# Will this change to a Trainium2 kernel pass its check?

The kernel runs 3 model parts in a row (aimv2, helium, llama1b) on the 8 cores of one Trainium2 chip. It is written with Tile and Bass and kept as a source tree under src/, which a build step joins into one file. The check builds it, runs it in the instruction-level simulator with the race detector on, and compares the outputs with a reference. The source before the change passes.

## The change

~~~diff
--- a/src/aimv2/front.py
+++ b/src/aimv2/front.py
@@ -1,13 +1,13 @@
 from src.aimv2 import attend, norm, qkv
 from src.common import pe
 def run(nc, A, L, W, R):
-    norm.gains(nc, A, L, W)
-    pe.warm(nc, A, L, 9)
+    pe.warm(nc, A, L, 13)
     factors = [norm.factor(nc, A, L, W, i) for i in range(4)]
     turned, hT = {}, {}
     def turn(i):
         turned[i] = norm.turn(nc, A, L, W, R, i, norm.rows(nc, A, L, i, factors[i]))
     turn(0)
+    norm.gains(nc, A, L, W)
     pe.warm(nc, A, L, 2)
     turn(1)
     hT[0] = norm.gain(nc, A, L, R, 0, turned[0])
--- a/src/aimv2/loads.py
+++ b/src/aimv2/loads.py
@@ -7,7 +7,7 @@
     x, ident = ins["aimv2_x"], slice(0, 128)
     W.load("consts", table[:, ident], part=A["consts"][:, ident], key="ident", queue=nc.scalar)
     for i in range(4):
-        W.load("a_x", x[config.rows_of(i):config.rows_of(i) + 128, :], part=A["a_x"][:, i, :], key=("a_x", i))
+        W.load("a_x", x[config.rows_of(i):config.rows_of(i) + 128, :], part=A["a_x"][:, i, :], key=("a_x", i), queue=nc.scalar if i % 2 else None)
     for c, g in enumerate(("aimv2_g_a", "aimv2_g_m")):
         W.load("a_g2", ins[g][:].rearrange("(p k) -> p k", k=8), part=A["a_g2"][:, c, :], key=("a_g2", c), queue=nc.scalar)
     for name in ("k", "q", "v"):
--- a/src/aimv2/mlp.py
+++ b/src/aimv2/mlp.py
@@ -22,11 +22,11 @@
         L.dve.last(A[f"a_hid{c}"], A[f"a_sil{c}"])
         L.act.last(A[f"a_sil{c}"])
         L.pe.last(A[f"a_hmT{c}"])
-def down(nc, A, L, R, name):
+def down(nc, A, L, R, name, banks):
     c, first, count = config.PARTS[name]
     w = config.PIECES[c][1]
     n = 64 // w
-    for j in range(count // n):
+    for j in banks:
         bank = R.take(nc.tensor)
         for i in range(n):
             last = pe.group(nc, A.f32(bank)[:, i * 8 * w:(i + 1) * 8 * w],
@@ -34,5 +34,5 @@
         at = L.pe.up(last)
         out = A[f"a_yp{name}"][:, :, j * n:(j + 1) * n, :].rearrange("p s c t -> p c s t")
         evac.leave(nc, A, L, R, "dve" if j % 2 else "act", bank, at, out, A.f32(bank).rearrange("p (c s t) -> p c s t", c=n, s=8))
-    L.ends(A, act=f"a_yp{name}", dve=f"a_yp{name}")
+        L.ends(A, **{"dve" if j % 2 else "act": f"a_yp{name}"})
 
--- a/src/aimv2/stages.py
+++ b/src/aimv2/stages.py
@@ -41,14 +41,13 @@
         L.ends(A, pe="a_wo a_mixS a_sq ones consts", act="a_xrT a_x1 a_sq a_rs eps", dve="a_xrT a_x1 a_xg a_g a_rs")
     for c in range(3):
         K.X.move(K.A[f"a_hmT{c}"][:, :, :, :], K.A[f"a_hm{c}"][:, :, :], repeat="R p k t -> S p R k t")
-    K.resume("last", h_loads.raw("v"), h_loads.output(0, 1, 2))
     with K.section("helium_fold_q") as (nc, A, L, W, R):
         fold.gains(nc, A, L, W)
         fold.chunks(nc, A, L, W, "q", range(6))
         L.ends(A, dve="h_g2 h_g")
         angles.turn(nc, A, L, R)
         pe.warm(nc, A, L, 20)
-def up(K, c, folds):
+def up(K, c, folds, *more):
     with K.section(f"aimv2_up{c}") as (nc, A, L, W, R):
         if c == 2:
             nc.scalar.preload_act_table_set("silu_and_others")
@@ -56,18 +55,23 @@
             hidden.up(nc, A, L, R, c, m)
             for name, ks in folds[m]:
                 fold.chunks(nc, A, L, W, name, ks)
+            if m == 0 and more:
+                L.pe.hold(nc.sync, 1)
+                for load in more:
+                    load(nc, A, W, K.ins)
         if c:
             nc.scalar.preload_act_table_set(norms.TABLES)
         L.ends(A, pe="a_wg a_wu")
-def down(K, name, folds=()):
+def down(K, name, banks=(0, 1), folds=()):
     c, _, count = config.PARTS[name]
     with K.section(f"aimv2_down{name}") as (nc, A, L, W, R):
-        hidden.down(nc, A, L, R, name)
+        hidden.down(nc, A, L, R, name, banks)
         for what, ks in folds:
             fold.chunks(nc, A, L, W, what, ks)
         L.ends(A, pe=f"a_wd a_hid{c}")
-    K.X.move(K.A[f"a_rp{name}"][:, :, :, :], K.A[f"a_yp{name}"][:, :, :, :].rearrange("p s k t -> p (s k t)"), "parts",
-             rearrange="R p (S k t) -> S p R k t", sizes=dict(R=8, S=8, k=count, t=config.PIECES[c][1]))
+    if banks[-1] == 1:
+        K.X.move(K.A[f"a_rp{name}"][:, :, :, :], K.A[f"a_yp{name}"][:, :, :, :].rearrange("p s k t -> p (s k t)"), "parts",
+                 rearrange="R p (S k t) -> S p R k t", sizes=dict(R=8, S=8, k=count, t=config.PIECES[c][1]))
 def close(K, c):
     names = [name for name, (piece, _, _) in config.PARTS.items() if piece == c]
     with K.section(f"aimv2_close{c}") as (nc, A, L, W, R):
--- a/src/common/norms.py
+++ b/src/common/norms.py
@@ -4,14 +4,14 @@
 TABLES = "natural_log_exp_and_others"
 EPS = {1e-5: 0, 1e-6: 1}
 def constants(nc, A, L):
+    L.dve.hold(nc.tensor, L.dve.up(nc.vector.memset(A["zeros"][:, :], 0.0)))
+    L.dve.last(A["zeros"])
     for value, c in EPS.items():
         L.pool.up(nc.gpsimd.memset(A["eps"][:, c:c + 1], value))
     L.pool.up(nc.gpsimd.memset(A["ones"][:, :], 1.0))
-    L.pool.up(nc.gpsimd.memset(A["zeros"][:, :], 0.0))
     L.pool.up(nc.gpsimd.memset(A["row1"][:, :], 1.0))
-    L.pool.last(A["eps"], A["ones"], A["zeros"], A["row1"])
+    L.pool.last(A["eps"], A["ones"], A["row1"])
     L.pool.hold(nc.scalar, L.pool.n)
-    L.pool.hold(nc.tensor, L.pool.n)
 def root(nc, A, L, sums, out, n, eps):
     rows = sums.shape[0]
     a = L.act.up(nc.scalar.activation(out=out, in_=sums, func=ACT.Ln, scale=1.0 / n, bias=A["eps"][0:rows, EPS[eps]:EPS[eps] + 1]))
--- a/src/helium/qkv.py
+++ b/src/helium/qkv.py
@@ -10,27 +10,26 @@
         out = A.f32(bank)[:, c * w:(c + 1) * w].rearrange("p (i r t) -> p r i t", r=8, t=16)
         last = pe.group(nc, out, ((A[name][:, k, at:at + 128], y[:, :, k, :].rearrange("p r (i t) -> p r i t", t=16)) for k in range(8)))
     return bank, L.pe.up(last)
-def first(nc, A, L, R, part):
-    cs = rope.tables(nc, A, L, R, part, rope.factors(nc, A, L, R, part))
+def factors(nc, A, L, R, part):
+    rope.tables(nc, A, L, R, part, rope.factors(nc, A, L, R, part))
+    L.ends(A, dve=f"h_csT h_csr{part} h_rs{part}")
+def keys(nc, A, L, R, part):
     bank, n = product(nc, A, L, R, part, 0)
-    L.dve.hold(nc.vector, cs)
-    d = rope.products(nc, A, L, part, bank, n, 0, 2)
+    rope.products(nc, A, L, part, bank, n, 0, 2)
     R.free(bank, L.dve)
-    L.ends(A, pe="h_fq h_fk", dve=f"h_csT h_csr{part}")
-    return d
-def second(nc, A, L, R, part, d=0):
+    L.ends(A, pe=f"a_yT{part} h_fq h_fk", dve=f"h_csr{part} h_qc{part}")
+def values(nc, A, L, R, part):
     w = 128 * (1 + part)
     bank, n = product(nc, A, L, R, part, 2)
-    rope.sums(nc, A, L, R, part, 0, 2, d)
-    L.dve.hold(nc.vector, d)
-    d = rope.products(nc, A, L, part, bank, n, 2, 3)
-    v = A[f"h_vb{part}"][:, :]
-    n = L.dve.up(nc.vector.tensor_tensor(out=v, in0=A.f32(bank)[:, w:2 * w], in1=A[f"h_rs{part}"][:, :], op=ALU.mult))
+    rope.products(nc, A, L, part, bank, n, 2, 3)
+    L.dve.up(nc.vector.tensor_tensor(out=A[f"h_vb{part}"][:, :], in0=A.f32(bank)[:, w:2 * w], in1=A[f"h_rs{part}"][:, :], op=ALU.mult))
     R.free(bank, L.dve)
-    rope.sums(nc, A, L, R, part, 2, 3, d)
-    L.dve.hold(nc.tensor, n)
+    L.ends(A, pe=f"a_yT{part} h_fq h_fv", dve=f"h_rs{part} h_csr{part} h_qc{part} h_vb{part}")
+def sums(nc, A, L, R, part):
+    v = A[f"h_vb{part}"]
+    for a, b in ((0, 2), (2, 3)):
+        rope.sums(nc, A, L, R, part, a, b, 0)
     evac.turned(nc, A, L, R, "act", [v[:, i * 128:(i + 1) * 128] for i in range(1 + part)], consts.get(A, "ident"),
                 128, 128, A["h_v"][:, part:2 * part + 1, :], "p (i e) -> p i e", e=128)
-    L.ends(A, pe=f"a_yT{part} h_fq h_fv h_qc{part} h_vb{part} consts", act="h_qr h_v",
-           dve=f"h_rs{part} h_csr{part} h_qc{part} h_vb{part}")
+    L.ends(A, pe=f"h_qc{part} h_vb{part} consts", act="h_qr h_v")
 
--- a/src/helium/stages.py
+++ b/src/helium/stages.py
@@ -6,16 +6,18 @@
     with K.section("helium_scout") as (nc, A, L, W, R):
         scouting.run(nc, A, L, R)
     K.X.move(K.A["h_scoutA"][:, :, :, :], K.A["h_scout"][:, :, :], repeat="R p h t -> S p R h t")
-def project(K, p):
-    with K.section(f"helium_qkv{p}") as (nc, A, L, W, R):
-        qkv.second(nc, A, L, R, p, qkv.first(nc, A, L, R, p))
-def project_first(K):
-    with K.section("helium_kq1") as (nc, A, L, W, R):
-        qkv.first(nc, A, L, R, 1)
-        L.ends(A, pe="a_yT1", dve="h_rs1 h_qc1")
-def project_second(K):
-    with K.section("helium_qv1") as (nc, A, L, W, R):
-        qkv.second(nc, A, L, R, 1)
+def factors(K, p):
+    with K.section(f"helium_factors{p}") as (nc, A, L, W, R):
+        qkv.factors(nc, A, L, R, p)
+def keys(K, p):
+    with K.section(f"helium_keys{p}") as (nc, A, L, W, R):
+        qkv.keys(nc, A, L, R, p)
+def values(K, p):
+    with K.section(f"helium_values{p}") as (nc, A, L, W, R):
+        qkv.values(nc, A, L, R, p)
+def sums(K, p):
+    with K.section(f"helium_sums{p}") as (nc, A, L, W, R):
+        qkv.sums(nc, A, L, R, p)
 def touch(K):
     with K.section("helium_touch") as (nc, A, L, W, R):
         scouting.touch(nc, A, L)
--- a/src/llama1b/project.py
+++ b/src/llama1b/project.py
@@ -13,16 +13,18 @@
     L.dve.up(nc.vector.tensor_reduce(out=A["l_s16"][:, :], in_=A["l_sq"][:, :, :].rearrange("p j b -> p b j"), axis=X, op=ALU.add))
     L.ends(A, act="h_x3A l_sq", dve="h_x3A l_h l_g l_sq l_s16")
 def run(nc, A, L, R):
-    other = R.take(nc.tensor)
+    bank, other = R.keep(R.take(nc.tensor)), R.take(nc.tensor)
+    def product(name, first, width):
+        return pe.group(nc, A.f32(bank)[0:16, first:first + width], ((A["l_h"][:, j, :], A[name][:, j, :]) for j in range(16)))
+    product("l_wk", 256, 64)
+    product("l_wv", 320, 64)
     ss = A.f32(other)[0:16, 0:1]
     n = L.pe.up(nc.tensor.matmul(ss, A["l_s16"][:, :], A["l_ones"][:, :], start=True, stop=True))
+    L.pe.up(product("l_wq", 0, 256))
     L.pe.hold(nc.scalar, n)
-    n = norms.root(nc, A, L, ss, A["l_rs"][:, :], 2048, config.EPS)
+    norms.root(nc, A, L, ss, A["l_rs"][:, :], 2048, config.EPS)
     R.free(other, L.act)
-    bank = R.take(nc.tensor)
-    for name, cols in (("l_wk", slice(256, 320)), ("l_wv", slice(320, 384)), ("l_wq", slice(0, 256))):
-        last = pe.group(nc, A.f32(bank)[0:16, cols], ((A["l_h"][:, j, :], A[name][:, j, :]) for j in range(16)))
-    q = L.pe.up(last)
+    L.pe.last(A.banks[bank])
     L.ends(A, pe="l_h l_wq l_wk l_wv l_s16 l_ones", act="l_rs eps")
-    return bank, q, n
+    return bank
 
--- a/src/llama1b/rope.py
+++ b/src/llama1b/rope.py
@@ -2,9 +2,7 @@
 from src.common import consts, evac
 from src.llama1b import config
 ALU = mybir.AluOpType
-def turn(nc, A, L, R, bank, q, rs):
-    L.pe.hold(nc.vector, q)
-    L.act.hold(nc.vector, rs)
+def turn(nc, A, L, R, bank):
     psum, a, b = A.f32(bank)[0:16, :], A["l_a"], A["l_b"]
     x = psum[:, 0:320].rearrange("p (h c e) -> p h c e", h=5, c=2)
     def table(name, c):
--- a/src/llama1b/stages.py
+++ b/src/llama1b/stages.py
@@ -22,7 +22,10 @@
         L.dve.hold(nc.gpsimd, 1)
 def project(K):
     with K.section("llama1b_project") as (nc, A, L, W, R):
-        rope.turn(nc, A, L, R, *projections.run(nc, A, L, R))
+        K.held = projections.run(nc, A, L, R)
+def turn(K):
+    with K.section("llama1b_rope") as (nc, A, L, W, R):
+        rope.turn(nc, A, L, R, K.held)
 def place(K):
     with K.section("llama1b_place") as (nc, A, L, W, R):
         rope.place(nc, A, L, R)
--- a/src/schedule.py
+++ b/src/schedule.py
@@ -13,66 +13,76 @@
     with K.exchanges():
         aimv2.attention(K)
         aimv2.output(K)
-        aimv2.up(K, 0, ((("q", (6,)),), (("q", (7,)),), (("k", (0, 1)),)))
-        aimv2.down(K, "0", (("k", (2, 3)),))
+        aimv2.up(K, 0, ((("q", (6,)),), (("q", (7,)),), (("k", (0, 1)),)), h_loads.raw("v"), h_loads.output(0, 1, 2))
+        aimv2.down(K, "0", folds=(("k", (2, 3)),))
         K.resume("parts", h_loads.output(3), l_loads.weights("k", "v"))
         aimv2.up(K, 1, ((("k", (4, 5, 6)),), (("k", (7,)), ("v", (0, 1))), (("v", (2, 3, 4)),)))
         aimv2.close(K, 0)
-        aimv2.down(K, "10")
+        aimv2.down(K, "10", (0,))
         aimv2.factor(K, 0)
-        aimv2.down(K, "11", (("v", (5, 6, 7)),))
+        aimv2.down(K, "10", (1,))
+        aimv2.down(K, "11", folds=(("v", (5, 6, 7)),))
         helium.touch(K)
         K.resume("parts", l_loads.weights("q"))
         aimv2.up(K, 2, ((), (), ()))
         helium.scout(K)
         aimv2.close(K, 1)
-        aimv2.down(K, "2")
+        aimv2.down(K, "2", (0,))
         aimv2.factor(K, 1)
+        aimv2.down(K, "2", (1,))
         llama.tables(K)
         helium.residual(K, (0,))
         helium.answer(K)
         K.resume("last", l_loads.cache("K"), l_loads.cache("V"), l_loads.output)
-        helium.project(K, 0)
+        helium.factors(K, 0)
+        helium.keys(K, 0)
+        helium.values(K, 0)
+        helium.factors(K, 1)
+        helium.sums(K, 0)
+        helium.keys(K, 1)
         helium.scores(K, 0)
+        helium.values(K, 1)
+        llama.gain(K)
+        llama.project(K)
         helium.divide(K, 0)
         helium.turn_weights(K, 0)
         helium.mix(K, 0)
-        helium.project_first(K)
-        llama.gain(K)
+        llama.turn(K)
+        llama.pairs(K, "K", (0,))
+        llama.keys(K, range(0, 4))
+        helium.sums(K, 1)
+        llama.place(K)
+        llama.pairs(K, "K", (1,))
+        llama.keys(K, range(4, 8))
+        llama.scores(K)
+        helium.scores(K, 1)
         helium.send(K, 0)
-        llama.project(K)
-        helium.project_second(K)
-        llama.pairs(K, "K")
-        llama.keys(K, range(0, 8))
-        llama.place(K)
-        llama.scores(K)
-        for i in (1, 2):
-            helium.scores(K, i)
+        llama.exponents(K)
         helium.divide(K, 1)
+        helium.scores(K, 2)
+        llama.divide(K)
         helium.turn_weights(K, 1)
-        llama.exponents(K)
-        helium.divide(K, 2)
-        llama.pairs(K, "V", (0,))
-        llama.divide(K)
+        llama.turn_weights(K)
         helium.mix(K, 1)
         helium.send(K, 1)
+        for c in (0, 1):
+            llama.pairs(K, "V", (c,))
+        helium.divide(K, 2)
+        llama.mix(K)
         helium.turn_weights(K, 2)
-        llama.turn_weights(K)
-        llama.pairs(K, "V", (1,))
         helium.mix(K, 2)
         helium.send(K, 2)
-        llama.mix(K)
+        llama.output(K)
+        helium.residual(K, (1, 2))
+        helium.output(K, 0)
+        store_block(K, outs, 0, 2)
         aimv2.close(K, 2)
-        helium.residual(K, (1, 2))
-        llama.output(K)
-        helium.output(K, 0)
         aimv2.rows(K)
         for c in range(3):
             aimv2.result(K, c)
         for i in range(4):
             rows = slice(i * 128, (i + 1) * 128)
             store(K, outs[0][rows, :], K.A["a_y0A"][:, i, :])
-        store_block(K, outs, 0, 2)
         helium.output(K, 1)
         helium.output(K, 2)
         store_block(K, outs, 1)
~~~

## Review

The diff moves norm.gains behind turn(0) in src/aimv2/front.py and moves the memset of zeros from the Pool engine to DVE in src/common/norms.py. Which lines of src define or use gains, zeros, the a_g2 tile and the a_g tile that the front section depends on?

~~~text
$ grep -rnE 'gains\(|"zeros"|a_g2|"a_g"|a_g\b|norms\.constants|constants\(' src
src/aimv2/stages.py:14:        norms.constants(nc, A, L)
src/aimv2/stages.py:15:        cache.constants(nc, A, L)
src/aimv2/stages.py:41:        L.ends(A, pe="a_wo a_mixS a_sq ones consts", act="a_xrT a_x1 a_sq a_rs eps", dve="a_xrT a_x1 a_xg a_g a_rs")
src/aimv2/stages.py:46:        fold.gains(nc, A, L, W)
src/aimv2/norm.py:5:def gains(nc, A, L, W):
src/aimv2/norm.py:6:    W.hold(nc.vector, ("a_g2", 0), ("a_g2", 1))
src/aimv2/norm.py:7:    L.dve.up(nc.vector.tensor_copy(out=A["a_g"][:, :, :], in_=A["a_g2"][:, :, :]))
src/aimv2/norm.py:8:    L.dve.last(A["a_g2"])
src/aimv2/norm.py:33:                                             in1=A["a_g"][:, 0, ks].unsqueeze(2).to_broadcast((128, 4, 128)), op=ALU.mult))
src/aimv2/output.py:26:    L.dve.up(nc.vector.tensor_tensor(out=A["a_xg"][:, ks, :], in0=x1, in1=A["a_g"][:, 1, ks].unsqueeze(2).to_broadcast((128, 4, 64)),
src/aimv2/front.py:4:    norm.gains(nc, A, L, W)
src/aimv2/front.py:52:           dve="a_x a_g a_ss a_hs a_hT a_kT a_p a_pT a_stat")
src/aimv2/plan.py:4:    ("a_x", (128, 4, 1024), BF), ("a_xr", (64, 1024), BF), ("a_g2", (128, 2, 8), BF), ("a_g", (128, 2, 8), F32),
src/aimv2/loads.py:12:        W.load("a_g2", ins[g][:].rearrange("(p k) -> p k", k=8), part=A["a_g2"][:, c, :], key=("a_g2", c), queue=nc.scalar)
src/common/consts.py:12:TENSORS = [("consts", (128, TOTAL), BF), ("pick", (128, PICK), BF), ("ones", (128, 128), BF), ("zeros", (128, 128), BF),
src/common/pe.py:12:    zeros = A["zeros"]
src/common/norms.py:6:def constants(nc, A, L):
src/common/norms.py:10:    L.pool.up(nc.gpsimd.memset(A["zeros"][:, :], 0.0))
src/common/norms.py:12:    L.pool.last(A["eps"], A["ones"], A["zeros"], A["row1"])
src/llama1b/stages.py:18:        cache.gains(nc, A, L, R)
src/llama1b/cache.py:2:def constants(nc, A, L):
src/llama1b/cache.py:13:def gains(nc, A, L, R):
src/helium/fold.py:5:def gains(nc, A, L, W):
~~~

The grep placed the definition of gains at src/aimv2/norm.py line 5 with its W.hold on nc.vector, and a reader of a_g at line 33. What waits does norm.turn, norm.factor and norm.gain carry, and does any of them order the a_g write before its read once gains runs after turn(0)?

~~~text
$ cat -n src/aimv2/norm.py | sed -n '1,45p'
1	from concourse import mybir
2	from src.aimv2 import config
3	from src.common import consts, norms, pe
4	ALU = mybir.AluOpType
5	def gains(nc, A, L, W):
6	    W.hold(nc.vector, ("a_g2", 0), ("a_g2", 1))
7	    L.dve.up(nc.vector.tensor_copy(out=A["a_g"][:, :, :], in_=A["a_g2"][:, :, :]))
8	    L.dve.last(A["a_g2"])
9	def factor(nc, A, L, W, i):
10	    ss = A["a_ss"][:, i:i + 1]
11	    W.hold(nc.scalar, ("a_x", i))
12	    L.act.hold(nc.scalar, norms.square_sum(nc, L, A["a_x"][:, i, :], A["a_junk"][:, :], ss))
13	    return norms.root(nc, A, L, ss, A["a_ss"][:, 4 + i:5 + i], 1024, config.EPS)
14	def rows(nc, A, L, i, at):
15	    L.act.hold(nc.vector, at)
16	    return norms.scale_rows(nc, L, A["a_hs"][:, i, :], A["a_x"][:, i, :], A["a_ss"][:, 4 + i:5 + i])
17	def turn(nc, A, L, W, R, i, at):
18	    W.hold(nc.tensor, "ident")
19	    L.dve.hold(nc.tensor, at)
20	    banks = []
21	    for g in range(2):
22	        bank = R.take(nc.tensor)
23	        last = pe.turn(nc, [A.f32(bank)[:, k * 128:(k + 1) * 128] for k in range(4)],
24	                       [A["a_hs"][:, i, 4 * g + k::8] for k in range(4)], consts.get(A, "ident"))
25	        banks.append((bank, L.pe.up(last)))
26	    return banks
27	def gain(nc, A, L, R, i, banks):
28	    for g, (bank, at) in enumerate(banks):
29	        L.pe.hold(nc.vector, at)
30	        ks = slice(4 * g, 4 * g + 4)
31	        n = L.dve.up(nc.vector.tensor_tensor(out=A["a_hT"][:, ks, i * 128:(i + 1) * 128],
32	                                             in0=A.f32(bank).rearrange("p (k t) -> p k t", k=4),
33	                                             in1=A["a_g"][:, 0, ks].unsqueeze(2).to_broadcast((128, 4, 128)), op=ALU.mult))
34	        R.free(bank, L.dve)
35	    return n
~~~

The diff has calls such as L.ends, L.dve.up, L.pool.hold, R.take and K.X.move whose meaning bears on the hazards. Which files and lines of src define these methods?

~~~text
$ grep -rnE '^ *(class|def) ' src/common
src/common/kit.py:4:class Kit:
src/common/kit.py:5:    def __init__(self, tc, ins, tables, received):
src/common/kit.py:14:    def exchanges(self):
src/common/kit.py:18:    def warm(self, count):
src/common/kit.py:21:    def resume(self, group, *loads):
src/common/kit.py:29:    def section(self, name):
src/common/arena.py:4:def width(shape, dtype):
src/common/arena.py:9:class Arena:
src/common/arena.py:10:    def __init__(self, nc):
src/common/arena.py:13:    def place(self, name, shape, dtype=BF):
src/common/arena.py:18:    def plan(self, *tables):
src/common/arena.py:30:    def __getitem__(self, name):
src/common/arena.py:32:    def f32(self, b):
src/common/arena.py:34:    def bf16(self, b):
src/common/stream.py:1:class Stream:
src/common/stream.py:2:    def __init__(self, nc, A, lanes):
src/common/stream.py:5:    def open(self):
src/common/stream.py:8:    def load(self, name, src, part=None, key=None, queue=None):
src/common/stream.py:22:    def hold(self, engine, *keys):
src/common/lanes.py:2:class Lane:
src/common/lanes.py:3:    def __init__(self, home, name):
src/common/lanes.py:5:    def up(self, ins, by=1):
src/common/lanes.py:9:    def hold(self, engine, n):
src/common/lanes.py:13:    def last(self, *tensors):
src/common/lanes.py:15:class Lanes:
src/common/lanes.py:16:    def __init__(self, tc, loads):
src/common/lanes.py:20:    def engine(self, nc, on):
src/common/lanes.py:22:    def ends(self, A, **names):
src/common/lanes.py:27:    def section(self, name):
src/common/evac.py:4:def copy(nc, L, on, out, in_, scale=1.0):
src/common/evac.py:9:def leave(nc, A, L, R, on, bank, at, out, in_, scale=1.0):
src/common/evac.py:15:def product(nc, A, L, R, on, pairs, rows, columns, out):
src/common/evac.py:19:def turned(nc, A, L, R, on, blocks, ident, rows, width, out, view=None, **sizes):
src/common/consts.py:14:def table():
src/common/consts.py:17:    def at(name):
src/common/consts.py:31:def get(arena, name, rows=128):
src/common/consts.py:34:def feature(arena, m):
src/common/ring.py:1:class Ring:
src/common/ring.py:2:    def __init__(self, A, banks):
src/common/ring.py:4:    def open(self):
(64 lines in all)
~~~

norm.py line 33 reads a_g on nc.vector after line 29, a wait on the PE lane alone, and line 7 writes a_g on nc.vector with no later wait of its own. What do Lane.hold, Lane.last, Lanes.ends and Lanes.section in src/common/lanes.py clear, count and order between the end of one section and the start of the next?

~~~text
$ cat -n src/common/lanes.py | sed -n '1,60p'
1	from contextlib import contextmanager
2	class Lane:
3	    def __init__(self, home, name):
4	        self.home, self.sem, self.n, self.seen = home, home.tc.alloc_semaphore(name), 0, {}
5	    def up(self, ins, by=1):
6	        ins.then_inc(self.sem, by)
7	        self.n += by
8	        return self.n
9	    def hold(self, engine, n):
10	        if n > self.seen.get(engine.engine, 0):
11	            engine.wait_ge(self.sem, n)
12	            self.seen[engine.engine] = n
13	    def last(self, *tensors):
14	        self.home.done.setdefault((self.sem, self.n), []).extend(t[:] for t in tensors)
15	class Lanes:
16	    def __init__(self, tc, loads):
17	        self.tc, self.done = tc, None
18	        self.pe, self.act, self.dve, self.pool = (Lane(self, n) for n in ("pe", "act", "dve", "pool"))
19	        self.loads = [Lane(self, f"load{i}") for i in range(loads)]
20	    def engine(self, nc, on):
21	        return (nc.vector, self.dve) if on == "dve" else (nc.scalar, self.act)
22	    def ends(self, A, **names):
23	        for lane, text in names.items():
24	            if text:
25	                getattr(self, lane).last(*(A[name] for name in text.split()))
26	    @contextmanager
27	    def section(self, name):
28	        lanes = [self.pe, self.act, self.dve, self.pool, *self.loads]
29	        for lane in lanes:
30	            lane.n, lane.seen = 0, {}
31	        self.done = {}
32	        with self.tc.tile_critical(name=name, done=self.done):
33	            yield
34	            for lane in lanes:
35	                if lane.n:
36	                    self.done.setdefault((lane.sem, lane.n), [])
37	        self.done = None
~~~

src/common/lanes.py lines 28 to 37 restart all lane counts per section and hand done to tile_critical; lines 13 to 14 name tiles against one count. The diff moves loads of raw v and output from K.resume into aimv2.up behind L.pe.hold(nc.sync, 1). What does Kit.resume in src/common/kit.py order before such loads, and how does K.section build W and R?

~~~text
$ cat -n src/common/kit.py | sed -n '1,50p'
1	from contextlib import contextmanager
2	from concourse.mybir import EngineType as E
3	from src.common import arena, consts, exchange, lanes, pe, ring, stream
4	class Kit:
5	    def __init__(self, tc, ins, tables, received):
6	        self.tc, self.nc, self.ins, self.received = tc, tc.nc, ins, received
7	        self.A = arena.Arena(self.nc)
8	        self.A.plan(*tables)
9	        self.table = self.nc.inline_tensor(consts.table(), "consts")
10	        self.L = lanes.Lanes(tc, 12)
11	        self.W, self.R = stream.Stream(self.nc, self.A, self.L), ring.Ring(self.A, range(7))
12	        self.X, self.pid, self.held = None, None, None
13	    @contextmanager
14	    def exchanges(self):
15	        ordered = {E.PE, E.DVE, E.Pool, E.SP}
16	        with self.tc.manual_schedule(engines=ordered), exchange.opened(self.tc, [self.A[n][:] for n in self.received], 28) as self.X:
17	            yield
18	    def warm(self, count):
19	        with self.section("warm") as (nc, A, L, W, R):
20	            pe.warm(nc, A, L, count)
21	    def resume(self, group, *loads):
22	        self.X.settle(group)
23	        with self.section("resume") as (nc, A, L, W, R):
24	            L.pool.hold(nc.sync, L.pool.up(nc.gpsimd.memset(A["tick"][:, :], 0.0)))
25	            L.pool.last(A["tick"])
26	            for load in loads:
27	                load(nc, A, W, self.ins)
28	    @contextmanager
29	    def section(self, name):
30	        with self.L.section(name):
31	            self.W.open()
32	            self.R.open()
33	            self.A.ready.clear()
34	            yield self.nc, self.A, self.L, self.W, self.R
~~~

The diff drops L.dve.hold(nc.vector, cs) and L.dve.hold(nc.vector, d) in src/helium/qkv.py and L.act.hold(nc.vector, rs) in src/llama1b/rope.py, and separates h_qc and h_vb products from their sums. Which lines of src/helium read or write these tiles, and with which holds?

~~~text
$ grep -rnE '\.hold\(|h_qc|h_vb|h_csr|h_rs|h_csT|l_rs|h_raw|R\.(take|free|keep)|self\.(free|held|keep|queue)|def (take|free|keep)' src/helium
src/helium/stages.py:15:        L.ends(A, pe="a_yT1", dve="h_rs1 h_qc1")
src/helium/angles.py:3:    W.hold(nc.gpsimd, ("h_cs", 0), ("h_cs", 1))
src/helium/angles.py:9:                    consts.get(A, "ident"), 128, 128, A["h_csT"][:, c, :].rearrange("p (t i) -> p i t", i=3), "p (i t) -> p i t", i=3)
src/helium/angles.py:11:    L.act.last(A["h_csT"])
src/helium/output.py:5:    bank, y, at = R.take(nc.tensor), A[f"a_yT{min(i, 1)}"], 16 * max(i - 1, 0)
src/helium/output.py:13:    bank = R.take(nc.tensor)
src/helium/output.py:17:    L.pe.hold(nc.vector, L.pe.up(last))
src/helium/output.py:19:    R.free(bank, L.dve)
src/helium/output.py:23:    bank = R.take(nc.tensor)
src/helium/rope.py:5:    w, bank = 128 * (1 + part), R.take(nc.tensor)
src/helium/rope.py:15:    L.pe.hold(nc.vector, n)
src/helium/rope.py:17:        out=A[f"h_csr{part}"][:, :, here], in0=A["h_csT"][:, :, first + here.start:first + here.stop],
src/helium/rope.py:19:    L.dve.up(nc.vector.tensor_copy(out=A[f"h_rs{part}"][:, here], in_=rs))
src/helium/rope.py:20:    R.free(bank, L.dve)
src/helium/rope.py:24:    L.pe.hold(nc.vector, at)
src/helium/rope.py:27:        out=A[f"h_qc{part}"][:, :, a:b, :], in0=x.unsqueeze(1).to_broadcast((128, 2, b - a, w)),
src/helium/rope.py:28:        in1=A[f"h_csr{part}"][:, :, :].unsqueeze(2).to_broadcast((128, 2, b - a, w)), op=ALU.mult))
src/helium/rope.py:30:    w, bank = 128 * (1 + part), R.take(nc.tensor)
src/helium/rope.py:31:    L.dve.hold(nc.tensor, at)
src/helium/rope.py:33:    x = A[f"h_qc{part}"]
src/helium/plan.py:6:    ("h_cs", (128, 2, 3, 64), BF), ("h_cs2", (128, 2, 3, 64, 2), BF), ("h_csT", (128, 2, 384), BF),
src/helium/plan.py:14:    TENSORS += [(f"h_rs{_p}", (128, _n), F32), (f"h_csr{_p}", (128, 2, _n), F32), (f"h_qc{_p}", (128, 2, 3, _n), BF), (f"h_vb{_p}", (128, _n), BF)]
src/helium/scout.py:6:    y, banks = A["a_yT0"], [R.take(nc.tensor) for _ in range(2)]
src/helium/scout.py:19:    L.pe.hold(nc.vector, at[0])
src/helium/scout.py:20:    L.dve.hold(nc.vector, n)
src/helium/scout.py:21:    x, cs = A.f32(banks[0]), A["h_csr0"]
src/helium/scout.py:28:    R.free(banks[0], L.dve)
src/helium/scout.py:29:    L.pe.hold(nc.vector, at[1])
src/helium/scout.py:30:    L.dve.hold(nc.vector, n)
src/helium/scout.py:31:    v = L.dve.up(nc.vector.tensor_tensor(out=A["s_vb"][:, :], in0=A.f32(banks[1])[:, 0:32], in1=A["h_rs0"][:, 0:32], op=ALU.mult))
src/helium/scout.py:32:    R.free(banks[1], L.dve)
src/helium/scout.py:33:    bank = R.take(nc.tensor)
src/helium/scout.py:35:    L.dve.hold(nc.tensor, n)
src/helium/scout.py:37:    L.dve.hold(nc.tensor, v)
src/helium/scout.py:42:    at[0].hold(nc.tensor, at[1])
src/helium/scout.py:43:    bank = R.take(nc.tensor)
src/helium/scout.py:46:    L.pe.hold(nc.vector, n)
src/helium/scout.py:50:    R.free(bank, L.act)
src/helium/scout.py:51:    L.act.hold(nc.vector, n)
src/helium/scout.py:53:    L.dve.hold(nc.tensor, softmax.weigh(nc, L, p[:, :], st[:, 2:3]))
(63 lines in all)
~~~

The helium grep showed waits of nc.vector on its own lane at src/helium/scout.py lines 20 and 30, like the wait the diff drops in qkv.first; kit.py line 22 makes resume settle a group first. Since norm.py line 33 now reads a_g soon after line 7 writes it on the same engine, does docs/ say that one engine's own instructions are ordered in memory without a wait?

~~~text
$ grep -rnE 'same[- ]engine|same queue|program order|in[- ]order|pipelin|own (engine|writes|results|instructions)|overlap.*(instruction|engine)|race detector|happens[- ]before' docs
(library or docs, not printed)
~~~

The docs grep pointed to docs/trainium-docs/engines/02-vector-engine.md: line 325 is about a read after a write on the same engine, and lines 333, 342 and 354 mention held instructions or the race detector. What does the page say of an unwaited write such as norm.py line 7 followed by the read at line 33?

~~~text
$ cat -n docs/trainium-docs/engines/02-vector-engine.md | sed -n '322,358p'
(library or docs, not printed)
~~~

The page answered, line 325, that raw bass has to place the semaphore between a write and a read on one engine by hand; in its model, lines 333 to 340, an instruction is held on a change of start quadrant, or right behind one whose pointer scalar and another input of the same memory start in different quadrants. The tiles in norm.py are taken from partition 0 on. What does lib/concourse say about pairs on one engine?

~~~text
$ grep -rnE '(same[- _]engine|in[- ]order|program[- _]order|relaxed|intra[- ]engine).*|race_detect(or|ion)[^(]*(RAW|raw|engine|order)' lib/concourse
(library or docs, not printed)
~~~

The lib grep left open what the detector does with a pair on one engine. norm.py line 33 reads a_g after a wait for the PE count of turn(0). What stands between gains and the first gain in src/aimv2/front.py, lines 8 to 16 or so, and does turn(1) add a wait on nc.vector there?

~~~text
$ cat -n src/aimv2/front.py | sed -n '1,53p'
1	from src.aimv2 import attend, norm, qkv
2	from src.common import pe
3	def run(nc, A, L, W, R):
4	    norm.gains(nc, A, L, W)
5	    pe.warm(nc, A, L, 9)
6	    factors = [norm.factor(nc, A, L, W, i) for i in range(4)]
7	    turned, hT = {}, {}
8	    def turn(i):
9	        turned[i] = norm.turn(nc, A, L, W, R, i, norm.rows(nc, A, L, i, factors[i]))
10	    turn(0)
11	    pe.warm(nc, A, L, 2)
12	    turn(1)
13	    hT[0] = norm.gain(nc, A, L, R, 0, turned[0])
14	    first = qkv.banks(nc, R)
15	    qkv.block(nc, A, L, W, first, 0, "kqv", hT[0])
16	    turn(2)
17	    hT[1] = norm.gain(nc, A, L, R, 1, turned[1])
18	    at = qkv.block(nc, A, L, W, first, 1, "kqv", hT[1])
19	    for name in "kqv":
20	        qkv.leave(nc, A, L, R, first, 0, name, "act", at)
21	    turn(3)
22	    hT[2] = norm.gain(nc, A, L, R, 2, turned[2])
23	    second = qkv.banks(nc, R)
24	    qkv.block(nc, A, L, W, second, 2, "kqv", hT[2])
25	    hT[3] = norm.gain(nc, A, L, R, 3, turned[3])
26	    at = qkv.block(nc, A, L, W, second, 3, "kq", hT[3])
27	    qkv.leave(nc, A, L, R, second, 1, "k", "dve", at)
28	    qkv.leave(nc, A, L, R, second, 1, "q", "act", at)
29	    s = {i: attend.scores(nc, A, L, R, i) for i in (0, 1)}
30	    e = {i: attend.exponents(nc, A, L, R, i, *s[i]) for i in (0, 1)}
31	    at = qkv.block(nc, A, L, W, second, 3, "v", 0)
32	    qkv.leave(nc, A, L, R, second, 1, "v", "act", at)
33	    s |= {i: attend.scores(nc, A, L, R, i) for i in (2, 3)}
34	    mix, m, c = {}, {}, {}
35	    def mixed(i):
36	        if i % 2 == 0:
37	            mix[i // 2] = R.take(nc.tensor)
38	        m[i] = attend.mix(nc, A, L, i, mix[i // 2], c[i])
39	    for i in range(4):
40	        d = attend.divide(nc, A, L, i, e[i])
41	        if i + 2 < 4:
42	            e[i + 2] = attend.exponents(nc, A, L, R, i + 2, *s[i + 2])
43	        c[i] = attend.turn(nc, A, L, R, i, d, "dve" if i == 3 else "act")
44	        if i:
45	            mixed(i - 1)
46	        pe.warm(nc, A, L, 1)
47	    attend.hand_over(nc, A, L, R, 0, mix[0], m[1])
48	    mixed(3)
49	    attend.hand_over(nc, A, L, R, 1, mix[1], m[3])
50	    L.dve.last(A["a_mixT"])
51	    L.ends(A, pe="a_hs a_hT a_wq a_wk a_wv a_qT a_kT a_v a_p a_pT consts", act="a_x a_junk a_ss eps a_qT a_kT a_v a_p a_pT a_stat",
52	           dve="a_x a_g a_ss a_hs a_hT a_kT a_p a_pT a_stat")
~~~

With the detector's rule left open by the lib grep, the existing source is the best evidence. Which waits do square_sum, root and scale_rows in src/common/norms.py place on the engine that made their own input, and does any of them make nc.vector wait for its own lane before norm.py line 33?

~~~text
$ cat -n src/common/norms.py | sed -n '1,40p'
1	from concourse import mybir
2	ALU = mybir.AluOpType
3	ACT = mybir.ActivationFunctionType
4	TABLES = "natural_log_exp_and_others"
5	EPS = {1e-5: 0, 1e-6: 1}
6	def constants(nc, A, L):
7	    for value, c in EPS.items():
8	        L.pool.up(nc.gpsimd.memset(A["eps"][:, c:c + 1], value))
9	    L.pool.up(nc.gpsimd.memset(A["ones"][:, :], 1.0))
10	    L.pool.up(nc.gpsimd.memset(A["zeros"][:, :], 0.0))
11	    L.pool.up(nc.gpsimd.memset(A["row1"][:, :], 1.0))
12	    L.pool.last(A["eps"], A["ones"], A["zeros"], A["row1"])
13	    L.pool.hold(nc.scalar, L.pool.n)
14	    L.pool.hold(nc.tensor, L.pool.n)
15	def root(nc, A, L, sums, out, n, eps):
16	    rows = sums.shape[0]
17	    a = L.act.up(nc.scalar.activation(out=out, in_=sums, func=ACT.Ln, scale=1.0 / n, bias=A["eps"][0:rows, EPS[eps]:EPS[eps] + 1]))
18	    L.act.hold(nc.scalar, a)
19	    return L.act.up(nc.scalar.activation(out=out, in_=out, func=ACT.Exp, scale=-0.5))
20	def square_sum(nc, L, x, junk, out):
21	    return L.act.up(nc.scalar.activation(out=junk, in_=x, func=ACT.Square, accum_out=out))
22	def scale_rows(nc, L, out, x, factor):
23	    return L.dve.up(nc.vector.tensor_scalar(out=out, in0=x, scalar1=factor, scalar2=None, op0=ALU.mult))
~~~

front.py and norms.py showed no wait of nc.vector on its own lane: gain at norm.py line 29 waits for turn(0), and front.py line 13 calls it after turn(1). root at norms.py line 18 waits for its own lane. Does lib/concourse state whether the race detector orders two instructions of one engine with no semaphore between them?

~~~text
$ grep -rnE '([Rr]ace|unwaited|unordered|detector).*(same engine|one engine|own engine|engine'"'"'s|its engine|pipeline|held)|(same engine|one engine|engine'"'"'s own).*([Rr]ace|unwaited|unordered|semaphore|overlap|in flight)' lib/concourse
(library or docs, not printed)
~~~

The last grep did not show the detector's rule for one engine; it pointed to lib/concourse/tile.py line 1675, not opened. The page on the Vector engine, line 325, has raw bass place the semaphore between a write and a read on one engine by hand. Does the check report the unwaited pair of norm.py lines 7 and 33 on a_g, with the other hazards left open?

## Verdict

1. The change moves norm.gains from front.py line 4 to after turn(0) at line 10. It writes a_g on nc.vector (norm.py line 7); gain reads it there (line 33).
2. Before, gains preceded rows(0) on the DVE lane. turn(0) made PE wait for the count of rows(0) (norm.py line 19), which includes the count of gains; gain(0) waited for PE (line 29). The write was thus ordered before the read through PE.
3. Now rows(0) precedes gains, so the PE count of turn(0) no longer covers gains. turn(1) waits for rows(1), which follows gains, but gain(0) waits for turned[0] alone. rows(1) waits on ACT, and factor (lines 9 to 13) holds on loads and ACT. These lines leave no wait between the write and the first read.
4. The Vector page, line 325, reports stale reads between two consecutive DVE ops without a semaphore (trn2, default relaxed ordering; an op between them also cured it) and leaves that semaphore to the writer of raw bass. Its model of held instructions, lines 333 to 340, goes by start quadrants, and these tiles start at partition 0. norms.py line 18 waits on its own lane likewise. The detector's code was not read; a report on a_g is likely.
5. Open: bytes under the raw v and output loads moved into up0, the dropped resume settle, the reordered exchanges, and the bank kept through K.held across sections. The dropped holds in qkv.py and rope.py now cross sections; Tile likely orders those. Zeros has a DVE hold for PE.
6. Step 3 weighs most: data race.

Forecast: data race.

## The check

~~~text
tile_stack_aimv2_helium_llama1b.py: 47 modules, 1538 lines
E   concourse.bass_interp.WorkerRaceCondition: Worker process crashed during simulation: 1 (exit code 1), 2 (exit code 1), 3 (exit code 1), 4 (exit code 1), 5 (exit code 1), 6 (exit code 1), 7 (exit code 1), 8 (exit code 1)
E   Worker 1 raised bass_rust.RaceCondition: Single-core race (core 0)
E   READ(timed_kernel/a_g_182) without proper synchronization with prior op WRITE(timed_kernel/a_g_182) which is DVE instruction #3, but this READ is only synchronized with DVE instructions through #2.
E   Prior Instruction I-371 : DVE TensorCopy wait:S[load6]>=16 out=[dt.float32@timed_kernel/a_g_182_set:[[16, 128], [1, 16]]] in=[dt.bfloat16@timed_kernel/a_g2_181_set:[[16, 128], [1, 16]]]  update:S[dve]++1 layer=timed_kernel
E   Current Instruction I-386 : DVE TensorTensor wait:S[pe]>=2 out=[dt.bfloat16@timed_kernel/a_hT_96_set:[[4096, 128], [512, 4], [1, 128]]] in=[dt.float32@bank0_set:[[512, 128], [1, 512]], dt.float32@timed_kernel/a_g_182_set:[[16, 128], [1, 4], [0, 128]]] op=AluOpType.mult  update:S[dve]++1 layer=timed_kernel
E   Prior WRITE AP: PhysicalAccessPattern(ap=[[16, 128], [1, 16]], offset=0, dtype=dt.float32, dynamic_ap_info=None, memref='timed_kernel/a_g_182', memsetref='timed_kernel/a_g_182_set', shape_register=None, bass_ap=None)
E   Current READ AP: PhysicalAccessPattern(ap=[[16, 128], [1, 4], [0, 128]], offset=0, dtype=dt.float32, dynamic_ap_info=None, memref='timed_kernel/a_g_182', memsetref='timed_kernel/a_g_182_set', shape_register=None, bass_ap=None)
E   Shadow view of prior WRITE:31
E   Shadow view of current READ:70
E   Prior Instruction Traceback:
E     File "test_sim_stack_aimv2_helium_llama1b.py", line 1161, in test_tile_stack_aimv2_helium_llama1b
E       _rtest()
E     File "test_sim_stack_aimv2_helium_llama1b.py", line 867, in test_tile_stack_aimv2_helium_llama1b
E       _ret = tile_stack_aimv2_helium_llama1b_kernel(tc, ins, outs)
E     File "src/main.py:14, in tile_stack_aimv2_helium_llama1b_kernel
E       schedule__run(tc, ins, outs)
E     File "src/schedule.py:14, in schedule__run
E       aimv2_stages__attention(K)
E     File "src/aimv2/stages.py:25, in aimv2_stages__attention
E       aimv2_front__run(nc, A, L, W, R)
E     File "src/aimv2/front.py:10, in aimv2_front__run
E       aimv2_norm__gains(nc, A, L, W)
E     File "src/aimv2/norm.py:7, in aimv2_norm__gains
E       L.dve.up(nc.vector.tensor_copy(out=A["a_g"][:, :, :], in_=A["a_g2"][:, :, :]))
E   Current Instruction Traceback:
E     File "test_sim_stack_aimv2_helium_llama1b.py", line 1161, in test_tile_stack_aimv2_helium_llama1b
E       _rtest()
E     File "test_sim_stack_aimv2_helium_llama1b.py", line 867, in test_tile_stack_aimv2_helium_llama1b
E       _ret = tile_stack_aimv2_helium_llama1b_kernel(tc, ins, outs)
E     File "src/main.py:14, in tile_stack_aimv2_helium_llama1b_kernel
E       schedule__run(tc, ins, outs)
E     File "src/schedule.py:14, in schedule__run
E       aimv2_stages__attention(K)
E     File "src/aimv2/stages.py:25, in aimv2_stages__attention
E       aimv2_front__run(nc, A, L, W, R)
E     File "src/aimv2/front.py:13, in aimv2_front__run
E       hT[0] = aimv2_norm__gain(nc, A, L, R, 0, turned[0])
E     File "src/aimv2/norm.py:31, in aimv2_norm__gain
E       n = L.dve.up(nc.vector.tensor_tensor(out=A["a_hT"][:, ks, i * 128:(i + 1) * 128],
E   caused by RuntimeError: in instruction I-386: OpDebugInfo(OpDebugInfoData { op_name: None, tensorizer_id: None, filename: Some("tile_stack_aimv2_helium_llama1b.py"), lineno: Some(270), bass_funcname: Some("aimv2_norm__gain"), kernel_name: Some("test_tile_stack_aimv2_helium_llama1b:timed_kernel"), 
E   (The other workers' errors are in this exception's `raised`, and on stderr.)
1 failed
~~~

## Finding the cause

The check answered that the pair is reported: I-371 at norm.py line 7 is DVE instruction 3, and I-386 at line 31 waits for pe at 2 and is synchronized through DVE instruction 2. With a wait for the count of gains placed before gain(0), does the check get past a_g, and do any of the hazards left open then appear?

The message names a_g: the TensorCopy I-371 from src/aimv2/norm.py line 7 writes it as DVE instruction 3, and the TensorTensor I-386 from line 31, called at src/aimv2/front.py line 13, reads it while synchronized through DVE instruction 2. The moved line norm.gains set this off. Before, gains preceded rows(0), so the DVE count that PE awaited in turn(0), norm.py line 19, included gains, and the PE count that gain(0) awaits at line 29 passed that on. Now gains follows turn(0), so pe at 2 does not cover it, and rows(1) adds no such wait. The order of the two instructions on the Vector engine did not count as synchronization here.

~~~diff
--- a/src/aimv2/front.py
+++ b/src/aimv2/front.py
@@ -7,9 +7,10 @@
     def turn(i):
         turned[i] = norm.turn(nc, A, L, W, R, i, norm.rows(nc, A, L, i, factors[i]))
     turn(0)
-    norm.gains(nc, A, L, W)
+    gains = norm.gains(nc, A, L, W)
     pe.warm(nc, A, L, 2)
     turn(1)
+    L.dve.hold(nc.vector, gains)
     hT[0] = norm.gain(nc, A, L, R, 0, turned[0])
     first = qkv.banks(nc, R)
     qkv.block(nc, A, L, W, first, 0, "kqv", hT[0])
--- a/src/aimv2/norm.py
+++ b/src/aimv2/norm.py
@@ -4,8 +4,9 @@
 ALU = mybir.AluOpType
 def gains(nc, A, L, W):
     W.hold(nc.vector, ("a_g2", 0), ("a_g2", 1))
-    L.dve.up(nc.vector.tensor_copy(out=A["a_g"][:, :, :], in_=A["a_g2"][:, :, :]))
+    n = L.dve.up(nc.vector.tensor_copy(out=A["a_g"][:, :, :], in_=A["a_g2"][:, :, :]))
     L.dve.last(A["a_g2"])
+    return n
 def factor(nc, A, L, W, i):
     ss = A["a_ss"][:, i:i + 1]
     W.hold(nc.scalar, ("a_x", i))
~~~

The race on a_g should go away, since nc.vector waits for the count of gains before gain(0) reads the tile, and the later gains follow that wait on the same engine. The kernel likely passes; a second fault in the reordered sections or the moved loads remains possible.

~~~text
tile_stack_aimv2_helium_llama1b.py: 47 modules, 1540 lines
E   concourse.bass_interp.WorkerFailure: Worker process crashed during simulation: 2 (exit code 1), 4 (exit code 1), 7 (exit code 1)
E   Worker 2 raised RuntimeError: Attempt to read data for sbuf tensor timed_kernel/a_x1_159 (id: 71) accessed memory that's potentially conflicting with
E     - timed_kernel/l_yp_161 (debug: Some(OpDebugInfo(OpDebugInfoData { op_name: None, tensorizer_id: None, filename: Some("tile_stack_aimv2_helium_llama1b.py"), lineno: Some(710), bass_funcname: Some("common_arena__Arena.place"), kernel_name: Some("test_tile_stack_aimv2_helium_llama1b:timed_kernel"), 
E    [len(self.mem_ids) = 167]
E   caused by RuntimeError: in instruction I-2601: OpDebugInfo(OpDebugInfoData { op_name: None, tensorizer_id: None, filename: Some("tile_stack_aimv2_helium_llama1b.py"), lineno: Some(162), bass_funcname: Some("aimv2_close__reduce"), kernel_name: Some("test_tile_stack_aimv2_helium_llama1b:timed_kernel"), 
E   (The other workers' errors are in this exception's `raised`, and on stderr.)
1 failed
~~~

The check got past a_g, and a second fault appeared: the read of a_x1 in aimv2_close reduce finds bytes last written through l_yp. The diff moves llama.output and helium.output(K, 0) before aimv2.close(K, 2). Which lines of src place, write, read and release a_x1 and l_yp, and what else is placed with either?

~~~text
$ grep -rnE 'a_x1\b|l_yp|l_ypA|a_x1T|a_xrT|a_sil|a_rp|place\(|ADDR|BASE' src
src/aimv2/stages.py:41:        L.ends(A, pe="a_wo a_mixS a_sq ones consts", act="a_xrT a_x1 a_sq a_rs eps", dve="a_xrT a_x1 a_xg a_g a_rs")
src/aimv2/stages.py:73:        K.X.move(K.A[f"a_rp{name}"][:, :, :, :], K.A[f"a_yp{name}"][:, :, :, :].rearrange("p s k t -> p (s k t)"), "parts",
src/aimv2/output.py:9:                       128, 64, A["a_xrT"][:, :, :], "p (k t) -> p k t", k=8)
src/aimv2/output.py:20:    x1 = A["a_x1"][:, ks, :]
src/aimv2/output.py:21:    n = L.dve.up(nc.vector.tensor_tensor(out=x1, in0=out.rearrange("p (k t) -> p k t", k=4), in1=A["a_xrT"][:, ks, :], op=ALU.add))
src/aimv2/mlp.py:13:    sil = A[f"a_sil{c}"][0:w, m, :]
src/aimv2/mlp.py:22:        L.dve.last(A[f"a_hid{c}"], A[f"a_sil{c}"])
src/aimv2/mlp.py:23:        L.act.last(A[f"a_sil{c}"])
src/aimv2/close.py:12:    n = L.pe.up(pe.group(nc, out, ((consts.get(A, "ident"), A[f"a_rp{name}"][:, r, :, :]) for r in range(8))))
src/aimv2/close.py:13:    L.pe.last(A[f"a_rp{name}"])
src/aimv2/close.py:15:    n = L.dve.up(nc.vector.tensor_tensor(out=A[f"a_y{c}"][:, ks, :], in0=out, in1=A["a_x1"][:, ks, at:at + w], op=ALU.add))
src/aimv2/close.py:17:    L.dve.last(A[f"a_y{c}"], A["a_x1"])
src/aimv2/plan.py:11:    ("a_xrT", (128, 8, 64), BF), ("a_x1", (128, 8, 64), F32), ("a_sq", (128, 8, 64), BF), ("a_xg", (128, 8, 64), F32),
src/aimv2/plan.py:17:        (f"a_sil{_c}", (128, 3, 8 * _w), BF), (f"a_hid{_c}", (128, 3, 8 * _w), BF),
src/aimv2/plan.py:24:    TENSORS += [(f"a_yp{_n}", (128, 8, _k, config.PIECES[_c][1]), BF), (f"a_rp{_n}", (128, 8, _k, config.PIECES[_c][1]), BF)]
src/aimv2/plan.py:26:RECEIVED = ("a_mixS", "a_hmT0", "a_hmT1", "a_hmT2", "a_rp0", "a_rp10", "a_rp11", "a_rp2", "a_yT0", "a_yT1", "a_yrsA0", "a_yrsA1", "a_y0A")
src/schedule.py:54:        llama.place(K)
src/common/arena.py:3:BASE = 16512
src/common/arena.py:11:        self.nc, self.end, self.t, self.ready = nc, BASE, {}, {}
src/common/arena.py:13:    def place(self, name, shape, dtype=BF):
src/common/arena.py:25:                    self.place(name, *todo.pop(name))
src/common/arena.py:29:            self.place(name, shape, dtype)
src/common/layout.py:3:     ("a_sil0", "a_sil1", "a_sil2", "a_hid0", "a_hid1", "a_hid2", "l_K2", "l_V", "l_wq", "l_wk", "l_wv")),
src/common/layout.py:11:    (("a_x1", "a_xg"), ("l_yp",)),
src/build.py:20:    return SRC.parent / (module.replace(".", "/") + ".py")
src/build.py:47:        self.prefix = "" if name == "src.main" else name.removeprefix("src.").replace(".", "_") + "__"
src/build.py:181:    def place(name):
src/build.py:186:                place(x)
src/build.py:191:            place(name)
src/build.py:195:        where.append((len(out), name.replace(".", "/") + ".py"))
src/llama1b/stages.py:29:def place(K):
src/llama1b/stages.py:31:        rope.place(nc, A, L, R)
src/llama1b/stages.py:50:    K.X.to_first(K.A["l_rp"][:, :], lambda r: [(K.A["l_rp"][16 * r:16 * r + 16, :], K.A["l_yp"][:, :])])
src/llama1b/output.py:6:                     16, 512, A["l_yp"][:, cols])
src/llama1b/output.py:7:    L.ends(A, pe="l_M l_wo", act="l_yp", dve="l_yp")
src/llama1b/rope.py:21:def place(nc, A, L, R):
src/llama1b/plan.py:12:    ("l_dg", (64, 64), BF), ("l_M", (128, 2, 16), BF), ("l_yp", (16, 2048), BF), ("l_rp", (128, 2048), BF), ("l_y2", (16, 2048), BF),
~~~

Kit line 7 builds the arena and line 8 plans it from tables. How does src/common/arena.py assign addresses, and does a tile such as l_yp land on the bytes of another by a table entry or by an automatic search over lifetimes?

~~~text
$ cat -n src/common/arena.py | sed -n '1,40p'
1	from src.common import layout
2	from src.common.dtypes import BF, F32
3	BASE = 16512
4	def width(shape, dtype):
5	    n = 2 if dtype == BF else 4
6	    for s in shape[1:]:
7	        n *= s
8	    return (n + 31) // 32 * 32
9	class Arena:
10	    def __init__(self, nc):
11	        self.nc, self.end, self.t, self.ready = nc, BASE, {}, {}
12	        self.banks = [nc.alloc_psum_tensor(f"bank{i}", (128, 512), F32) for i in range(8)]
13	    def place(self, name, shape, dtype=BF):
14	        t = self.nc.alloc_sbuf_tensor_at(name, tuple(shape), dtype, offset=self.end)
15	        self.end += width(shape, dtype)
16	        self.t[name] = t
17	        return t
18	    def plan(self, *tables):
19	        todo = {name: (shape, dtype) for table in tables for name, shape, dtype in table}
20	        for generations in layout.REGIONS:
21	            start = top = self.end
22	            for names in generations:
23	                self.end = start
24	                for name in names:
25	                    self.place(name, *todo.pop(name))
26	                top = max(top, self.end)
27	            self.end = top
28	        for name, (shape, dtype) in todo.items():
29	            self.place(name, shape, dtype)
30	    def __getitem__(self, name):
31	        return self.t[name]
32	    def f32(self, b):
33	        return self.banks[b][:, :]
34	    def bf16(self, b):
35	        return self.banks[b][:, :].bitcast(BF)
~~~

The arena lays generations of one region on the same bytes, and src/common/layout.py line 11 puts l_yp over a_x1 and a_xg; src/aimv2/close.py line 15 reads a_x1. Which other regions are in the layout?

~~~text
$ cat -n src/common/layout.py | sed -n '1,40p'
1	REGIONS = (
2	    (("a_x", "a_hs", "a_hT", "a_wq", "a_wk", "a_wv", "a_qT", "a_kT", "a_v", "a_mixT"),
3	     ("a_sil0", "a_sil1", "a_sil2", "a_hid0", "a_hid1", "a_hid2", "l_K2", "l_V", "l_wq", "l_wk", "l_wv")),
4	    (("a_p",), ("a_yp0", "a_yp2"), ("a_rows0", "a_rows2")),
5	    (("a_pT",), ("a_yp10", "a_yp11"), ("a_rows1",)),
6	    (("a_wo",), ("l_KT", "l_wo")),
7	    (("h_wq", "h_wk", "h_wv"),
8	     ("h_qc0", "h_vb0", "h_qc1", "h_vb1", "h_qr", "h_p0", "h_p1", "h_p2", "l_pT", "l_dg", "l_vx", "l_M", "l_kn", "l_a", "l_b")),
9	    (("l_K",), ("h_pT1", "h_pT2", "l_p")),
10	    (("a_wg", "a_wu", "a_wd"), ("l_V20", "l_V21", "l_qk", "l_v", "h_rs1", "h_csr1"), ("l_y2",)),
11	    (("a_x1", "a_xg"), ("l_yp",)),
12	    (("h_cs", "h_cs2"), ("h_rs0", "h_csr0", "s_qc", "s_qr", "s_vb", "s_v", "s_p", "s_pT", "s_stat")),
13	)
~~~

The overlap of l_yp with a_x1 is fixed by position, so the order of llama.output and aimv2.close(K, 2) decides it. What does the changed schedule place around these sections?

~~~text
$ cat -n src/schedule.py | sed -n '8,87p'
8	from src.llama1b import plan as l_plan
9	from src.llama1b import stages as llama
10	def run(tc, ins, outs):
11	    K = kit.Kit(tc, ins, (consts.TENSORS, a_plan.TENSORS, h_plan.TENSORS, l_plan.TENSORS),
12	                a_plan.RECEIVED + h_plan.RECEIVED + l_plan.RECEIVED)
13	    with K.exchanges():
14	        aimv2.attention(K)
15	        aimv2.output(K)
16	        aimv2.up(K, 0, ((("q", (6,)),), (("q", (7,)),), (("k", (0, 1)),)), h_loads.raw("v"), h_loads.output(0, 1, 2))
17	        aimv2.down(K, "0", folds=(("k", (2, 3)),))
18	        K.resume("parts", h_loads.output(3), l_loads.weights("k", "v"))
19	        aimv2.up(K, 1, ((("k", (4, 5, 6)),), (("k", (7,)), ("v", (0, 1))), (("v", (2, 3, 4)),)))
20	        aimv2.close(K, 0)
21	        aimv2.down(K, "10", (0,))
22	        aimv2.factor(K, 0)
23	        aimv2.down(K, "10", (1,))
24	        aimv2.down(K, "11", folds=(("v", (5, 6, 7)),))
25	        helium.touch(K)
26	        K.resume("parts", l_loads.weights("q"))
27	        aimv2.up(K, 2, ((), (), ()))
28	        helium.scout(K)
29	        aimv2.close(K, 1)
30	        aimv2.down(K, "2", (0,))
31	        aimv2.factor(K, 1)
32	        aimv2.down(K, "2", (1,))
33	        llama.tables(K)
34	        helium.residual(K, (0,))
35	        helium.answer(K)
36	        K.resume("last", l_loads.cache("K"), l_loads.cache("V"), l_loads.output)
37	        helium.factors(K, 0)
38	        helium.keys(K, 0)
39	        helium.values(K, 0)
40	        helium.factors(K, 1)
41	        helium.sums(K, 0)
42	        helium.keys(K, 1)
43	        helium.scores(K, 0)
44	        helium.values(K, 1)
45	        llama.gain(K)
46	        llama.project(K)
47	        helium.divide(K, 0)
48	        helium.turn_weights(K, 0)
49	        helium.mix(K, 0)
50	        llama.turn(K)
51	        llama.pairs(K, "K", (0,))
52	        llama.keys(K, range(0, 4))
53	        helium.sums(K, 1)
54	        llama.place(K)
55	        llama.pairs(K, "K", (1,))
56	        llama.keys(K, range(4, 8))
57	        llama.scores(K)
58	        helium.scores(K, 1)
59	        helium.send(K, 0)
60	        llama.exponents(K)
61	        helium.divide(K, 1)
62	        helium.scores(K, 2)
63	        llama.divide(K)
64	        helium.turn_weights(K, 1)
65	        llama.turn_weights(K)
66	        helium.mix(K, 1)
67	        helium.send(K, 1)
68	        for c in (0, 1):
69	            llama.pairs(K, "V", (c,))
70	        helium.divide(K, 2)
71	        llama.mix(K)
72	        helium.turn_weights(K, 2)
73	        helium.mix(K, 2)
74	        helium.send(K, 2)
75	        llama.output(K)
76	        helium.residual(K, (1, 2))
77	        helium.output(K, 0)
78	        store_block(K, outs, 0, 2)
79	        aimv2.close(K, 2)
80	        aimv2.rows(K)
81	        for c in range(3):
82	            aimv2.result(K, c)
83	        for i in range(4):
84	            rows = slice(i * 128, (i + 1) * 128)
85	            store(K, outs[0][rows, :], K.A["a_y0A"][:, i, :])
86	        helium.output(K, 1)
87	        helium.output(K, 2)
~~~

By layout.py line 11 and schedule.py lines 75 and 79, llama.output now writes l_yp over a_x1 before aimv2.close(K, 2) reads it. Region line 10 ends with l_y2 alone. What are the shapes of l_V20, l_V21, l_y2 and l_yp in src/llama1b/plan.py, and would l_yp fit beside l_y2?

~~~text
$ cat -n src/llama1b/plan.py | sed -n '1,24p'
1	from src.common.dtypes import BF, F32
2	from src.llama1b import config
3	TENSORS = [
4	    ("l_wq", (128, 16, 256), BF), ("l_wk", (128, 16, 64), BF), ("l_wv", (128, 16, 64), BF), ("l_wo", (128, 2, 2048), BF),
5	    ("l_g2", (8, 256), BF), ("l_g", (128, 16), BF), ("l_cs", (16, 2, 32), BF), ("l_cos", (16, 2, 32), F32), ("l_sin", (16, 2, 32), F32),
6	    ("l_K", (128, 16, 4, 64), BF), ("l_V", (128, 16, 4, 64), BF), ("l_K2", (128, 8, 4, 2, 64), BF), ("l_V20", (128, 4, 4, 2, 64), BF),
7	    ("l_V21", (128, 4, 4, 2, 64), BF),
8	    ("l_KT", (128, 8, 512), BF), ("l_h", (128, 16, 16), BF), ("l_sq", (128, 16, 16), F32), ("l_s16", (128, 16), F32),
9	    ("l_ones", (128, 1), F32), ("l_rs", (16, 1), F32), ("l_a", (16, 5, 2, 32), F32), ("l_b", (16, 5, 2, 32), F32),
10	    ("l_qk", (16, 5, 64), BF), ("l_v", (16, 64), BF), ("l_Q", (128, 8 * config.PITCH), BF), ("l_kn", (128, 8), BF),
11	    ("l_vx", (64, 2, 64), BF), ("l_stat", (64, 8), F32), ("l_p", (64, 512), BF), ("l_pT", (128, 4, 64), BF),
12	    ("l_dg", (64, 64), BF), ("l_M", (128, 2, 16), BF), ("l_yp", (16, 2048), BF), ("l_rp", (128, 2048), BF), ("l_y2", (16, 2048), BF),
13	]
14	RECEIVED = ("l_rp",)
~~~

The candidate bytes for l_yp are those of a_wg, a_wu, a_wd, l_V20, l_V21, l_qk, l_v, h_rs1 and h_csr1 after their last use. Which lines of src read, write or release these and l_y2?

~~~text
$ grep -rnE 'l_V2|l_qk|l_v\b|h_rs|h_csr|l_y2|a_w[gud]\b' src
src/aimv2/stages.py:64:        L.ends(A, pe="a_wg a_wu")
src/aimv2/stages.py:71:        L.ends(A, pe=f"a_wd a_hid{c}")
src/aimv2/mlp.py:9:    for name in ("a_wg", "a_wu"):
src/aimv2/mlp.py:33:                            ((A["a_wd"][0:f, m, first + j * n + i::8], A[f"a_hid{c}"][0:f, m, :]) for m, (_, f) in enumerate(config.F_CHUNKS)))
src/aimv2/plan.py:6:    ("a_wo", (128, 8, 1024), BF), ("a_wg", (128, 8, 352), BF), ("a_wu", (128, 8, 352), BF), ("a_wd", (128, 3, 1024), BF),
src/aimv2/loads.py:23:    W.load("a_wg", interleaved(ins["aimv2_w_gate"]))
src/aimv2/loads.py:24:    W.load("a_wu", interleaved(ins["aimv2_w_up"]))
src/aimv2/loads.py:31:        W.load("a_wd", ins["aimv2_w_down"][at:at + w, :], part=A["a_wd"][0:w, m, :], key=("a_wd", m))
src/schedule.py:91:        store(K, outs[2][:, :], K.A["l_y2"][:, :])
src/common/layout.py:10:    (("a_wg", "a_wu", "a_wd"), ("l_V20", "l_V21", "l_qk", "l_v", "h_rs1", "h_csr1"), ("l_y2",)),
src/common/layout.py:12:    (("h_cs", "h_cs2"), ("h_rs0", "h_csr0", "s_qc", "s_qr", "s_vb", "s_v", "s_p", "s_pT", "s_stat")),
src/llama1b/mix.py:12:        values = A[f"l_V2{a // 4}"][:, a % 4, :, :, :]
src/llama1b/mix.py:24:    L.ends(A, pe="l_V20 l_V21 l_pT l_vx l_dg", act="l_M", dve="l_M")
src/llama1b/output.py:25:        evac.leave(nc, A, L, R, "dve" if n % 2 else "act", bank, at, A["l_y2"][:, cols], out)
src/llama1b/output.py:26:    L.ends(A, pe="l_rp consts", act="l_y2", dve="l_y2")
src/llama1b/rope.py:15:    v = L.dve.up(nc.vector.tensor_scalar(out=A["l_v"][:, :], in0=psum[:, 320:384], scalar1=A["l_rs"][:, :], scalar2=None, op0=ALU.mult))
src/llama1b/rope.py:18:    n = L.dve.up(nc.vector.tensor_tensor(out=A["l_qk"][:, :, :], in0=a[:, :, :, :].rearrange("p h c e -> p h (c e)"),
src/llama1b/rope.py:20:    L.ends(A, dve="l_a l_b l_rs l_cos l_sin l_qk l_v")
src/llama1b/rope.py:26:        last = nc.tensor.matmul(ps[:, g * 16:(g + 1) * 16], A["l_qk"][:, g, :], one, start=True, stop=True)
src/llama1b/rope.py:30:    v = L.pe.up(nc.tensor.matmul(vx, consts.get(A, "rep", 16), A["l_v"][:, :], start=True, stop=True))
src/llama1b/rope.py:41:    L.pe.last(A["l_qk"], A["l_v"], A["consts"])
src/llama1b/plan.py:6:    ("l_K", (128, 16, 4, 64), BF), ("l_V", (128, 16, 4, 64), BF), ("l_K2", (128, 8, 4, 2, 64), BF), ("l_V20", (128, 4, 4, 2, 64), BF),
src/llama1b/plan.py:7:    ("l_V21", (128, 4, 4, 2, 64), BF),
src/llama1b/plan.py:10:    ("l_qk", (16, 5, 64), BF), ("l_v", (16, 64), BF), ("l_Q", (128, 8 * config.PITCH), BF), ("l_kn", (128, 8), BF),
src/llama1b/plan.py:12:    ("l_dg", (64, 64), BF), ("l_M", (128, 2, 16), BF), ("l_yp", (16, 2048), BF), ("l_rp", (128, 2048), BF), ("l_y2", (16, 2048), BF),
src/llama1b/cache.py:21:    out = A["l_K2"][:, 4 * c:4 * c + 4, :, :, :] if which == "K" else A[f"l_V2{c}"][:, :, :, :, :]
src/llama1b/cache.py:24:    L.dve.last(A["l_" + which], A["l_K2" if which == "K" else f"l_V2{c}"])
src/helium/rope.py:17:        out=A[f"h_csr{part}"][:, :, here], in0=A["h_csT"][:, :, first + here.start:first + here.stop],
src/helium/rope.py:19:    L.dve.up(nc.vector.tensor_copy(out=A[f"h_rs{part}"][:, here], in_=rs))
src/helium/rope.py:28:        in1=A[f"h_csr{part}"][:, :, :].unsqueeze(2).to_broadcast((128, 2, b - a, w)), op=ALU.mult))
src/helium/plan.py:14:    TENSORS += [(f"h_rs{_p}", (128, _n), F32), (f"h_csr{_p}", (128, 2, _n), F32), (f"h_qc{_p}", (128, 2, 3, _n), BF), (f"h_vb{_p}", (128, _n), BF)]
src/helium/scout.py:21:    x, cs = A.f32(banks[0]), A["h_csr0"]
src/helium/scout.py:31:    v = L.dve.up(nc.vector.tensor_tensor(out=A["s_vb"][:, :], in0=A.f32(banks[1])[:, 0:32], in1=A["h_rs0"][:, 0:32], op=ALU.mult))
src/helium/scout.py:60:    for name in ("h_csr0", "h_rs0", "s_qc", "s_qr", "s_vb", "s_p", "s_pT", "s_stat"):
src/helium/scout.py:66:    L.ends(A, pe="s_qc s_qr s_vb s_v s_p s_pT consts", act="s_v s_p s_stat", dve="s_qc s_qr s_vb s_p s_pT s_stat h_csr0 h_csT h_rs0")
src/helium/qkv.py:15:    L.ends(A, dve=f"h_csT h_csr{part} h_rs{part}")
src/helium/qkv.py:20:    L.ends(A, pe=f"a_yT{part} h_fq h_fk", dve=f"h_csr{part} h_qc{part}")
src/helium/qkv.py:25:    L.dve.up(nc.vector.tensor_tensor(out=A[f"h_vb{part}"][:, :], in0=A.f32(bank)[:, w:2 * w], in1=A[f"h_rs{part}"][:, :], op=ALU.mult))
src/helium/qkv.py:27:    L.ends(A, pe=f"a_yT{part} h_fq h_fv", dve=f"h_rs{part} h_csr{part} h_qc{part} h_vb{part}")
~~~

The schedule names llama.mix at line 71 and llama.output at line 75. What do these sections in src/llama1b/stages.py run, and are bytes released by the mix free before l_yp is written?

~~~text
$ cat -n src/llama1b/stages.py | sed -n '1,75p'
1	from src.llama1b import cache
2	from src.llama1b import mix as mixing
3	from src.llama1b import output as projection
4	from src.llama1b import project as projections
5	from src.llama1b import rope
6	from src.llama1b import scores as scoring
7	def pairs(K, which, halves=(0, 1)):
8	    with K.section("llama1b_pairs") as (nc, A, L, W, R):
9	        for c in halves:
10	            cache.pairs(nc, A, L, W, which, c)
11	def keys(K, which):
12	    with K.section("llama1b_keys") as (nc, A, L, W, R):
13	        for a in which:
14	            cache.turn(nc, A, L, R, a)
15	def tables(K):
16	    with K.section("llama1b_tables") as (nc, A, L, W, R):
17	        cache.angles(nc, A, L, W)
18	        cache.gains(nc, A, L, R)
19	def gain(K):
20	    with K.section("llama1b_gain") as (nc, A, L, W, R):
21	        projections.gain(nc, A, L)
22	        L.dve.hold(nc.gpsimd, 1)
23	def project(K):
24	    with K.section("llama1b_project") as (nc, A, L, W, R):
25	        K.held = projections.run(nc, A, L, R)
26	def turn(K):
27	    with K.section("llama1b_rope") as (nc, A, L, W, R):
28	        rope.turn(nc, A, L, R, K.held)
29	def place(K):
30	    with K.section("llama1b_place") as (nc, A, L, W, R):
31	        rope.place(nc, A, L, R)
32	def scores(K):
33	    with K.section("llama1b_scores") as (nc, A, L, W, R):
34	        K.held = scoring.run(nc, A, L, R)
35	def exponents(K):
36	    with K.section("llama1b_exponents") as (nc, A, L, W, R):
37	        scoring.exponents(nc, A, L, R, *K.held)
38	def divide(K):
39	    with K.section("llama1b_divide") as (nc, A, L, W, R):
40	        scoring.divide(nc, A, L)
41	def turn_weights(K):
42	    with K.section("llama1b_turn") as (nc, A, L, W, R):
43	        mixing.turn(nc, A, L, R)
44	def mix(K):
45	    with K.section("llama1b_mix") as (nc, A, L, W, R):
46	        mixing.run(nc, A, L, R)
47	def output(K):
48	    with K.section("llama1b_output") as (nc, A, L, W, R):
49	        projection.parts(nc, A, L, R)
50	    K.X.to_first(K.A["l_rp"][:, :], lambda r: [(K.A["l_rp"][16 * r:16 * r + 16, :], K.A["l_yp"][:, :])])
51	def total(K):
52	    with K.section("llama1b_total") as (nc, A, L, W, R):
53	        projection.total(nc, A, L, R, projection.residual(nc, A, L, R))
~~~

The lines answered: l_yp and l_y2 are (16, 2048) BF, l_V20 and l_V21 4 x 4 x 2 x 64 BF, and mix.py line 24 releases both at schedule.py line 71, before llama.output at line 75. With l_yp placed behind l_y2 in that generation, does aimv2.close(K, 2) read a_x1 intact, and does the check pass?

The message names a read of a_x1 in aimv2_close reduce, I-2601, whose bytes l_yp may share. src/common/layout.py line 11 lays l_yp on the bytes of a_x1 and a_xg. src/aimv2/close.py line 15 adds a_x1 in each close. The change moved llama.output (src/schedule.py line 75) before aimv2.close(K, 2) (line 79), so the partial sums l_yp are written first and the close then reads their bytes instead of a_x1. Before, close(2) came first and the overlap was harmless. One way to keep the new order is to give l_yp other bytes: in layout.py line 10 the generation of l_y2 has room. A row of l_y2 takes 2048 x 2 = 4096 bytes and l_V20 4 x 4 x 2 x 64 x 2 = 4096, so l_yp there lies on l_V21.

~~~diff
--- a/src/common/layout.py
+++ b/src/common/layout.py
@@ -7,8 +7,8 @@
     (("h_wq", "h_wk", "h_wv"),
      ("h_qc0", "h_vb0", "h_qc1", "h_vb1", "h_qr", "h_p0", "h_p1", "h_p2", "l_pT", "l_dg", "l_vx", "l_M", "l_kn", "l_a", "l_b")),
     (("l_K",), ("h_pT1", "h_pT2", "l_p")),
-    (("a_wg", "a_wu", "a_wd"), ("l_V20", "l_V21", "l_qk", "l_v", "h_rs1", "h_csr1"), ("l_y2",)),
-    (("a_x1", "a_xg"), ("l_yp",)),
+    (("a_wg", "a_wu", "a_wd"), ("l_V20", "l_V21", "l_qk", "l_v", "h_rs1", "h_csr1"), ("l_y2", "l_yp")),
+    (("a_x1", "a_xg"),),
     (("h_cs", "h_cs2"), ("h_rs0", "h_csr0", "s_qc", "s_qr", "s_vb", "s_v", "s_p", "s_pT", "s_stat")),
 )
 
~~~

The conflict on a_x1 should go away, since l_yp then lies on l_V21, which llama.mix releases before llama.output writes. The kernel likely passes; a third fault, such as another crossing of shared bytes in the reordered sections, stays possible because several sections were not read.

~~~text
tile_stack_aimv2_helium_llama1b.py: 47 modules, 1540 lines
Relative error of output 0 in the simulator: 3.955e-03
Relative error of output 1 in the simulator: 6.253e-03
Relative error of output 2 in the simulator: 7.592e-03
1 passed
~~~

The fix was run again with one part left out at a time (lines of the changed kernel):
- src/aimv2/front.py:10: needed; without it: E   NameError: name 'gains' is not defined
- src/aimv2/front.py:13: needed; without it: E   concourse.bass_interp.WorkerRaceCondition: Worker process crashed during simulation: 1 (exit code 1), 2 (exit code 1), 3 (exit code 1), 4 (exit code 1), 5 (exit code 1), 6 (exit code 1), 7 (exit c
- src/aimv2/norm.py:7: needed; without it: E   NameError: name 'n' is not defined
- src/aimv2/norm.py:9: needed; without it: E   TypeError: '>' not supported between instances of 'NoneType' and 'int'
- src/common/layout.py:10: needed; without it: E   concourse.bass_interp.WorkerFailure: Worker process crashed during simulation: 1 (exit code 1), 2 (exit code 1), 3 (exit code 1), 6 (exit code 1), 8 (exit code 1)

## Why

The change moved norm.gains behind turn(0) in src/aimv2/front.py. Before, the PE count that gain(0) awaits (src/aimv2/norm.py line 29) covered the write of a_g; afterwards it did not, and the check raised RaceCondition on a_g. With L.dve.hold(nc.vector, gains) that report was gone; without it a race condition came back. Then llama.output wrote l_yp before aimv2.close(K, 2) read a_x1; with l_yp moved beside l_y2 the check passed.

The first try mended a_g alone: step 5 had not named the overlap of l_yp with a_x1 in src/common/layout.py line 11.

In these runs, a_g held where a wait before its first read covered its write, directly or through PE, and failed where none did; a_x1 held where l_yp was written after its last read or lay elsewhere.

Read before the verdict: src/aimv2/norm.py:1-45, src/common/lanes.py:1-60, src/common/kit.py:1-50, docs/trainium-docs/engines/02-vector-engine.md:322-358, src/aimv2/front.py:1-53, src/common/norms.py:1-40.
